# Will this change to a Trainium2 kernel pass its check?

The kernel runs 3 model parts in a row (eva02, sana, gemma270) on the 8 cores of one Trainium2 chip. It is written with Tile and Bass and kept as a source tree under src/, which a build step joins into one file. The check builds it, runs it in the instruction-level simulator with the race detector on, and compares the outputs with a reference. The source before the change passes.

## The change

~~~diff
--- a/src/sana/attend.py
+++ b/src/sana/attend.py
@@ -31,12 +31,10 @@
     for n in range(3):
         env.rows.open(c.ones, ar.bank(5 + n)[:, 0:CHUNK], "s_b_o", cols(n))
         nc.tensor.matmul(ar.bank(5 + n)[:, 0:CHUNK], c.ident, t["y"][:, cols(n)], start=False, stop=False)
-    spin(nc, s, ar, 4, c.ident, t["hT_s"][:].rearrange("p a b -> p (a b)")[:, 0:512], 8, [])
-def gather_states(env, s, t, free):
+    spin(nc, s, ar, 4, c.ident, t["hT_s"][:].rearrange("p a b -> p (a b)")[:, 0:512], 3, [])
+def gather_states(env, s, t):
     nc, ar, bd = env.nc, env.arena, t["bd"]
     ps = ar.bank(3)[:, 0:297].rearrange("p (j f) -> p j f", f=33)
-    for w in free:
-        s.pe.wait(*w)
     p = s.pe.sig(accumulate(nc, s, ar.bank(3)[:, 0:297], [(env.consts.ident, t["every"][:, r, :]) for r in range(8)]))
     got = []
     for q in range(4):
@@ -46,7 +44,7 @@
         for dst, src in ((bd[r, :, q * 32:q * 32 + 32], ps[r, :, 0:32]), (bd[r, :, 128 + q:129 + q], ps[r, :, 32:33])):
             n = lane.sig(nc.vector.tensor_copy(dst, src) if lane is s.dve else nc.scalar.copy(dst, src))
         got.append((lane, n))
-    spin(nc, s, ar, 4, env.consts.ident, t["hT_s"][:].rearrange("p a b -> p (a b)")[:, 0:512], 8, free)
+    spin(nc, s, ar, 4, env.consts.ident, t["hT_s"][:].rearrange("p a b -> p (a b)")[:, 0:512], 5, [])
     return got
 def mix(env, s, t, q, bd):
     nc, ar = env.nc, env.arena
--- a/src/sana/enter.py
+++ b/src/sana/enter.py
@@ -15,7 +15,7 @@
     norm.chunk(x[:, 0:128])
     norm.chunk(x[:, 512:1024], (s.dve, b))
     norm.finish()
-    spin(nc, s, ar, 7, env.consts.ident, t["hidT"][:, 0, 0:4, :].rearrange("p a b -> p (a b)"), 14, [])
+    spin(nc, s, ar, 7, env.consts.ident, t["hidT"][:, 0, 0:4, :].rearrange("p a b -> p (a b)"), 7, [])
     s.pe.wait(s.dve, b)
     for n in range(3):
         env.rows.open(env.consts.ones, ar.bank(n)[:, 0:CHUNK], "s_b_k", cols(n))
--- a/src/sana/layer.py
+++ b/src/sana/layer.py
@@ -1,19 +1,16 @@
 from src.common.ops import ADD
 from src.eva02 import hidden
 from src.gemma270 import cache, hand
-from src.common.warm import spin
 from src.sana import attend, enter, mlp
 from src.sana.config import CHUNK, cols
 def attention(env, s, t):
     q = attend.query(env, s, t)
     attend.open_residual(env, s, t)
-    free = cache.turn_keys(env, s, t, 2, [3, 4], lanes=(s.act, s.dve))
-    bd = attend.gather_states(env, s, t, free)
+    bd = attend.gather_states(env, s, t)
     env.stream.lift("states", s, s.pe, s.pe.n)
     mx = attend.mix(env, s, t, q, bd)
     norm = mlp.out_projection(env, s, t, mx)
-    free = cache.turn_keys(env, s, t, 3, [0, 1, 2])
-    mlp.second_norm(env, s, t, norm, free)
+    mlp.second_norm(env, s, t, norm)
     s.uses(*(t[n] for n in ("xh_s", "hT_s", "every", "qT", "bd", "mix_s", "mixT", "rden", "y")))
     s.uses(env.consts.half, env.vec_b.cols, env.rows.tile)
 def enter_section(env, t, ex, loads):
@@ -32,9 +29,9 @@
         nc.scalar.preload_act_table_set("gelu_apprx_tanh_and_others")
         up, down, x3 = [], [], mlp.keep_residual(env, s, t)
         own = mlp.up(env, s, t, 0, t["h2T_s"], up, (0, 1, 2), [], False)
-        spin(nc, s, env.arena, 4, env.consts.ident, t["h2T_s"][:, 0:4, :].rearrange("p a b -> p (a b)"), 3, [])
+        keys = [x for i in (2, 3) for x in cache.turn_keys(env, s, t, i, [6, 7], x3[1:], lanes=(s.dve,))]
         par = mlp.up(env, s, t, 1, t["h2T_s_par"], up, (3, 4, 5), [x3[2]], True)
-        done = mlp.down(env, s, t, 1, down, (6, 7, 0), par, False, [own[3]])
+        done = mlp.down(env, s, t, 1, down, (6, 7, 0), par, False, [own[3]] + keys)
         for n in range(3):
             lane = (s.dve, s.act, s.dve)[n]
             lane.wait(s.pe, done[n])
--- a/src/sana/mlp.py
+++ b/src/sana/mlp.py
@@ -17,11 +17,11 @@
     norm.finish()
     spin(nc, s, ar, 0, env.consts.ident, t["mixT"][:].rearrange("p a b -> p (a b)")[:, 0:512], 7, [])
     return norm
-def second_norm(env, s, t, norm, free):
+def second_norm(env, s, t, norm):
     nc, ar, xh, v = env.nc, env.arena, t["xh_s"], env.vec_b
     q = [norm.apply(xh[:, cols(n)], ar.bank(5 + n)[:, 0:CHUNK]) for n in range(3)]
     tiles = [(xh[:, k * 128:k * 128 + 128], q[k // 3], v("s_g_m", k), v("s_b_m", k), t["h2T_s"][:, k, :]) for k in range(9)]
-    got = Turner(nc, s, ar, env.consts.ident, tiles, [3, 4, 0, 1, 2], free, lanes=(s.act, s.dve)).all()
+    got = Turner(nc, s, ar, env.consts.ident, tiles, [3, 4, 0, 1, 2], lanes=(s.act, s.dve)).all()
     s.hold(*q[2], ar.pairs[2], ar.pairs[3])
     for i, bank in enumerate((3, 4, 0, 1, 2)):
         s.hold(*got[min(2 * i + 1, 8)], ar.pairs[bank // 2], t["h2T_s"])
--- a/src/schedule.py
+++ b/src/schedule.py
@@ -20,13 +20,12 @@
     st.add(gemma_loads.keys(g, 1))
     st.add(sana[:5])
     st.fence("stats")
-    st.add(sana[5:9])
+    st.add(sana[5:15])
+    st.fence("states")
+    st.add(sana[15:17])
     st.add(gemma_loads.keys(g, 2))
-    st.add(sana[9:12])
     st.add(gemma_loads.keys(g, 3))
-    st.add(sana[12:15])
-    st.fence("states")
-    st.add(sana[15:])
+    st.add(sana[17:])
     st.add(gemma_loads.weights(g))
 def run(env, outs):
     add_loads(env)
~~~

## Review

The change moves the two cache.turn_keys calls from attention into the MLP part of src/sana/layer.py, drops waits called free, shortens spins and reorders loads. The diff shows mlp.up on banks 0 to 2 and 3 to 5, mlp.down on 6, 7 and 0, and keep_residual returning x3. What does cache.turn_keys read, wait for, write and return, in src/gemma270/cache.py?

~~~text
$ cat -n src/gemma270/cache.py | sed -n '1,70p'
1	from src.gemma270.loads import KEY_TILES
2	def load_values(env, s, t, lane, n):
3	    nc = env.nc
4	    nc.sync.wait_ge(lane.sem, n)
5	    for b in range(2):
6	        src = env.ins["gemma270_v_past"][b, 0].rearrange("(p t) e -> p t e", p=128)
7	        for a in range(0, 17, 6):
8	            tiles = slice(a, min(a + 6, 17))
9	            nc.sync.dma_start(out=t["V"][:, b, tiles], in_=src[:, tiles]).then_inc(env.sem("values"), 16)
10	    s.uses(t["V"])
11	def turn_keys(env, s, t, i, banks, free=(), lanes=None):
12	    nc, ar = env.nc, env.arena
13	    b, t0, t1 = KEY_TILES[i]
14	    load, w = env.stream.take(s)
15	    lanes, read, n = lanes or (s.act,), {}, 0
16	    for j in range(2):
17	        for a in range(t0, t1, 4):
18	            z, bank, lane = min(a + 4, t1), banks[n % len(banks)], lanes[n % len(lanes)]
19	            for x in read.get(bank, free):
20	                s.pe.wait(*x)
21	            for k in range(a, z):
22	                v = nc.tensor.transpose(ar.bank16(bank)[:, (k - a) * 128:(k - a) * 128 + 128], w[:, k - t0, j * 128:j * 128 + 128], env.consts.ident)
23	            p = s.pe.sig(v)
24	            lane.wait(s.pe, p)
25	            dst, src = t["KT"][:, b, j, a * 128:z * 128], ar.bank16(bank)[:, 0:(z - a) * 128]
26	            read[bank] = [(lane, lane.sig(nc.scalar.copy(dst, src) if lane is s.act else nc.vector.tensor_copy(dst, src)))]
27	            n += 1
28	    env.stream.give(s, load, p)
29	    s.uses(t["KT"])
30	    return [x for r in read.values() for x in r]
~~~

The diff of src/sana/layer.py gave the calls around the moved code and x3[1:] as the list passed on. Which banks and waits do keep_residual, up, down and second_norm use in src/sana/mlp.py?

~~~text
$ cat -n src/sana/mlp.py | sed -n '1,80p'
1	from src.common.linear import accumulate
2	from src.common.norm import RowNorm
3	from src.common.ops import ADD, FN
4	from src.common.turn import Turner
5	from src.common.warm import spin
6	from src.sana.config import CHUNK, EPS, HIDDEN_TILES, cols, width
7	def out_projection(env, s, t, mx):
8	    nc, ar = env.nc, env.arena
9	    norm = RowNorm(env, s, "s_m", EPS)
10	    loads = [env.stream.take(s) for _ in range(3)]
11	    for n in range(3):
12	        pairs = [(t["mixT"][:, k, :], loads[k // 3][1][:, k % 3, cols(n)]) for k in range(9)]
13	        p = s.pe.sig(accumulate(nc, s, ar.bank(5 + n)[:, 0:CHUNK], pairs, True, mx))
14	        norm.chunk(ar.bank(5 + n)[:, 0:CHUNK], (s.pe, p))
15	    for n, _ in loads:
16	        env.stream.give(s, n, p)
17	    norm.finish()
18	    spin(nc, s, ar, 0, env.consts.ident, t["mixT"][:].rearrange("p a b -> p (a b)")[:, 0:512], 7, [])
19	    return norm
20	def second_norm(env, s, t, norm, free):
21	    nc, ar, xh, v = env.nc, env.arena, t["xh_s"], env.vec_b
22	    q = [norm.apply(xh[:, cols(n)], ar.bank(5 + n)[:, 0:CHUNK]) for n in range(3)]
23	    tiles = [(xh[:, k * 128:k * 128 + 128], q[k // 3], v("s_g_m", k), v("s_b_m", k), t["h2T_s"][:, k, :]) for k in range(9)]
24	    got = Turner(nc, s, ar, env.consts.ident, tiles, [3, 4, 0, 1, 2], free, lanes=(s.act, s.dve)).all()
25	    s.hold(*q[2], ar.pairs[2], ar.pairs[3])
26	    for i, bank in enumerate((3, 4, 0, 1, 2)):
27	        s.hold(*got[min(2 * i + 1, 8)], ar.pairs[bank // 2], t["h2T_s"])
28	def keep_residual(env, s, t):
29	    out = []
30	    for n in range(3):
31	        out.append((s.act, s.act.sig(env.nc.scalar.copy(t["x3"][:, cols(n)], env.arena.bank(5 + n)[:, 0:CHUNK]))))
32	    s.hold(*out[2], t["x3"])
33	    return out
34	def up(env, s, t, tile, src, loads, banks, free, give):
35	    nc, ar, v, got = env.nc, env.arena, env.vec_b, []
36	    for w in free:
37	        s.pe.wait(*w)
38	    for k in range(9):
39	        if k % 2 == 0 and len(loads) < 5:
40	            loads.append(env.stream.take(s))
41	        w = loads[k // 2][1][:, k % 2]
42	        for m in list(range(8)) + ([11, 8, 9, 10] if k == 8 else [8, 9, 10, 11]):
43	            p = width(m)
44	            ps = ar.bank(banks[m // 4])[0:p, m % 4 * 128:m % 4 * 128 + 128]
45	            x = nc.tensor.matmul(ps, w[:, m * 128:m * 128 + p], src[:, k, :], start=k == 0 and m % 4 == 0, stop=k == 8 and m in (3, 7, 10))
46	        n = s.pe.sig(x)
47	        if give and (k % 2 or k == 8):
48	            env.stream.give(s, loads[k // 2][0], n)
49	    s.act.wait(s.pe, n)
50	    for m in range(HIDDEN_TILES):
51	        p = width(m)
52	        ps = ar.bank(banks[m // 4])[0:p, m % 4 * 128:m % 4 * 128 + 128]
53	        a = s.act.sig(nc.scalar.activation(out=t["hidT_s"][0:p, tile, m, :], in_=ps, func=FN.Gelu_apprx_tanh, bias=v("s_b_mup", m)[0:p], scale=1.0))
54	        got.append((s.act, a))
55	    return got
56	def down(env, s, t, tile, loads, banks, hid, bias, free):
57	    nc, ar, done = env.nc, env.arena, {}
58	    for w in free:
59	        s.pe.wait(*w)
60	    for n in range(3):
61	        if bias:
62	            env.rows.open(env.consts.ones, ar.bank(banks[n])[:, 0:CHUNK], "s_b_mdown", cols(n))
63	    for k in range(HIDDEN_TILES):
64	        if k % 3 == 0 and len(loads) < 4:
65	            loads.append(env.stream.take(s))
66	        if hid:
67	            s.pe.wait(*hid[k])
68	        p = width(k)
69	        for n in range(3):
70	            x = nc.tensor.matmul(ar.bank(banks[n])[:, 0:CHUNK], t["hidT_s"][0:p, tile, k, :], loads[k // 3][1][0:p, k % 3, cols(n)], start=not bias and k == 0, stop=k == 11)
71	            if k == 11:
72	                done[n] = s.pe.sig(x)
73	    return done
~~~

In cache.py a fresh read dict per call means the first use of each bank waits for free, and the two moved calls both get banks 6 and 7 with free x3[1:]. Hazards: (a) call 3 overwriting bank 6 or 7 under call 2's DVE copy, (b) stream order or slots, (c) bank 3 in gather_states without free. Where are KEY_TILES and turn_keys used?

~~~text
$ grep -rnE 'KEY_TILES|turn_keys|def (take|give|lift|settle|fence|keys|weights)\b' src
src/sana/layer.py:10:    free = cache.turn_keys(env, s, t, 2, [3, 4], lanes=(s.act, s.dve))
src/sana/layer.py:15:    free = cache.turn_keys(env, s, t, 3, [0, 1, 2])
src/sana/enter.py:78:    cache.turn_keys(env, s, t, 1, [4, 5], lanes=(s.act,))
src/common/stream.py:15:    def fence(self, name):
src/common/stream.py:17:    def lift(self, name, s, lane, count):
src/common/stream.py:54:    def take(self, s):
src/common/stream.py:60:    def give(self, s, n, count):
src/common/stream.py:64:    def settle(self):
src/gemma270/cache.py:1:from src.gemma270.loads import KEY_TILES
src/gemma270/cache.py:11:def turn_keys(env, s, t, i, banks, free=(), lanes=None):
src/gemma270/cache.py:13:    b, t0, t1 = KEY_TILES[i]
src/gemma270/loads.py:2:KEY_TILES = ((0, 0, 9), (0, 9, 17), (1, 0, 9), (1, 9, 17))
src/gemma270/loads.py:3:def keys(g, i):
src/gemma270/loads.py:4:    b, t0, t1 = KEY_TILES[i]
src/gemma270/loads.py:6:def weights(g):
src/eva02/layer.py:22:        s.hold_all(cache.turn_keys(env, s, t, 0, [2, 3], lanes=(s.act, s.dve)), env.arena.pairs[1])
~~~

The lines read so far use lane.sig, lane.wait, hold, uses, bank and bank16 without their definitions. In which files of src/ are these defined?

~~~text
$ grep -rnE 'def (sig|wait|section|hold|uses|bank|bank16|pairs|spin|open)\b|class (Lane|Lanes|Arena|Stream|Section|Turner|RowNorm|Rows)' src
src/common/rowbias.py:12:    def wait(self, s):
src/common/rowbias.py:14:    def open(self, ones, out, key, cols, stop=False):
src/common/turn.py:2:class Turner:
src/common/norm.py:5:class RowNorm:
src/common/warm.py:1:def spin(nc, s, arena, bank, lhsT, rhs, n, ready):
src/common/arena.py:9:class Arena:
src/common/arena.py:23:    def bank(self, i):
src/common/arena.py:25:    def bank16(self, i):
src/common/stream.py:5:class Stream:
src/common/lanes.py:2:class Lane:
src/common/lanes.py:5:    def sig(self, inst):
src/common/lanes.py:9:    def wait(self, other, n):
src/common/lanes.py:15:class Section:
src/common/lanes.py:21:    def hold(self, lane, n, *tensors):
src/common/lanes.py:26:    def uses(self, *tensors):
src/common/lanes.py:36:class Lanes:
src/common/lanes.py:42:    def section(self, name):
src/eva02/mixing.py:11:    def open(self, ch, waits):
~~~

KEY_TILES[2] is (1, 0, 9), so six groups alternate banks 6 and 7 and the second call begins again on 6; its wait list is still open as hazard (a). What do sig, wait, section, hold and uses do in src/common/lanes.py, and does a wait cover more than its own semaphore?

~~~text
$ cat -n src/common/lanes.py | sed -n '1,80p'
1	from contextlib import contextmanager
2	class Lane:
3	    def __init__(self, eng, sem):
4	        self.eng, self.sem, self.n, self.seen = eng, sem, 0, {}
5	    def sig(self, inst):
6	        inst.then_inc(self.sem, 1)
7	        self.n += 1
8	        return self.n
9	    def wait(self, other, n):
10	        if n > self.seen.get(id(other), 0):
11	            self.seen[id(other)] = n
12	            self.eng.wait_ge(other.sem, n)
13	    def wait_dma(self, sem, n):
14	        self.eng.wait_ge(sem, n)
15	class Section:
16	    def __init__(self, nc, sems):
17	        self.pe, self.act, self.dve, self.pool = (
18	            Lane(e, s) for e, s in zip((nc.tensor, nc.scalar, nc.vector, nc.gpsimd), sems)
19	        )
20	        self.done, self.all, self.late, self.norm_read = {}, [], [], {}
21	    def hold(self, lane, n, *tensors):
22	        self.done.setdefault((lane.sem, n), []).extend(t[:] for t in tensors)
23	    def hold_all(self, waits, *tensors):
24	        for w in waits:
25	            self.hold(*w, *tensors)
26	    def uses(self, *tensors):
27	        self.all.extend(tensors)
28	    def close(self):
29	        for tensor, given in self.late:
30	            if not given():
31	                self.hold(self.pe, self.pe.n, tensor)
32	        lanes = [x for x in (self.pe, self.act, self.dve, self.pool) if x.n]
33	        for x in lanes:
34	            self.hold(x, x.n, *self.all)
35	        return self.done
36	class Lanes:
37	    def __init__(self, tc):
38	        self.tc = tc
39	        self.sets = [[tc.alloc_semaphore(f"{e}{i}") for e in ("pe", "act", "dve", "pool")] for i in range(2)]
40	        self.turn = 0
41	    @contextmanager
42	    def section(self, name):
43	        s = Section(self.tc.nc, self.sets[self.turn])
44	        self.turn ^= 1
45	        done = {}
46	        with self.tc.tile_critical(name=name, done=done):
47	            yield s
48	            done.update(s.close())
~~~

The grep placed take, give, fence, lift and settle in src/common/stream.py. Which waits does take put on the tensor engine, how are slots reused, and what order of takes is required?

~~~text
$ cat -n src/common/stream.py | sed -n '1,80p'
1	from src.common.arena import BF16, SLOTS, SLOT
2	class Load:
3	    def __init__(self, shape, parts):
4	        self.shape, self.parts = shape, parts
5	class Stream:
6	    def __init__(self, tc, arena):
7	        self.nc, self.arena = tc.nc, arena
8	        self.filled = [tc.alloc_semaphore(f"filled{i}") for i in range(SLOTS)]
9	        self.level = [0] * SLOTS
10	        self.slots = [arena.place(f"slot{i}", [128, SLOT // 2], BF16, "ring", i * SLOT) for i in range(SLOTS)]
11	        self.fences = {}
12	        self.loads, self.issued, self.taken, self.credit, self.target = [], 0, 0, {}, {}
13	    def add(self, loads):
14	        self.loads += loads
15	    def fence(self, name):
16	        self.fences[name] = len(self.loads)
17	    def lift(self, name, s, lane, count):
18	        del self.fences[name]
19	        self.pump(s, after=(lane, count))
20	    def slot(self, n):
21	        return self.slots[n % SLOTS]
22	    def view(self, n):
23	        shape = self.loads[n].shape
24	        size = 1
25	        for d in shape:
26	            size *= d
27	        flat = self.slot(n)[:, 0:size]
28	        if len(shape) == 1:
29	            return flat
30	        names = " ".join("abc"[:len(shape)])
31	        return flat.rearrange(f"p ({names}) -> p {names}", **dict(zip("abc", shape)))
32	    def pump(self, s, upto=None, after=None):
33	        if after:
34	            self.nc.sync.wait_ge(after[0].sem, after[1])
35	        while self.issued < min([upto or len(self.loads), len(self.loads), *self.fences.values()]):
36	            n = self.issued
37	            if n >= SLOTS:
38	                if n - SLOTS not in self.credit:
39	                    return
40	                lane, count = self.credit[n - SLOTS]
41	                if lane is not None:
42	                    self.nc.sync.wait_ge(lane.sem, count)
43	            view = self.view(n)
44	            for pick, src in self.loads[n].parts:
45	                self.nc.sync.dma_start(out=pick(view), in_=src).then_inc(self.filled[n % SLOTS], 16)
46	                self.level[n % SLOTS] += 16
47	            self.target[n] = self.level[n % SLOTS]
48	            s.hold(s.pe, max(s.pe.n, 1), self.slot(n))
49	            self.issued += 1
50	    def peek(self, n):
51	        return self.view(n)
52	    def landed(self, n):
53	        return self.filled[n % SLOTS], self.target[n]
54	    def take(self, s):
55	        n = self.taken
56	        self.taken += 1
57	        s.pe.wait_dma(self.filled[n % SLOTS], self.target[n])
58	        s.late.append((self.slot(n), lambda: n in self.credit))
59	        return n, self.view(n)
60	    def give(self, s, n, count):
61	        self.credit[n] = (s.pe, count)
62	        s.hold(s.pe, count, self.slot(n))
63	        self.pump(s)
64	    def settle(self):
65	        self.credit = {n: (None, 0) for n in self.credit}
66	def by_rows(src, k0, k1, pick=lambda v: v, cols=None, step=1):
67	    src = src[:, :] if cols is None else src[:, cols]
68	    out = []
69	    for k in range(k0, k1, step):
70	        n = min(step, k1 - k)
71	        part = src[k * 128:(k + n) * 128, :].rearrange("(k p) c -> p k c", k=n)
72	        out.append((lambda v, a=k - k0, b=k - k0 + n: pick(v)[:, a:b], part))
73	    return out
~~~

The change reorders the load list and moves the states fence. What is the whole load order in src/schedule.py around it, and in what order do the sections run?

~~~text
$ cat -n src/schedule.py | sed -n '1,80p'
1	from src.common import exchange
2	from src.common.outputs import Gathered
3	from src.eva02 import layer as eva02_layer
4	from src.eva02 import loads as eva02_loads
5	from src.eva02 import plan as eva02_plan
6	from src.gemma270 import layer as gemma_layer
7	from src.gemma270 import loads as gemma_loads
8	from src.gemma270 import plan as gemma_plan
9	from src.sana import layer as sana_layer
10	from src.sana import loads as sana_loads
11	from src.sana import plan as sana_plan
12	def add_loads(env):
13	    e, s, g = (lambda n: env.ins["eva02_" + n]), (lambda n: env.ins["sana_" + n]), (lambda n: env.ins["gemma270_" + n])
14	    eva, sana, st = eva02_loads.loads(e), sana_loads.loads(s), env.stream
15	    st.add(eva[:1])
16	    st.fence("start")
17	    st.add(eva[1:10])
18	    st.add(gemma_loads.keys(g, 0))
19	    st.add(eva[10:])
20	    st.add(gemma_loads.keys(g, 1))
21	    st.add(sana[:5])
22	    st.fence("stats")
23	    st.add(sana[5:9])
24	    st.add(gemma_loads.keys(g, 2))
25	    st.add(sana[9:12])
26	    st.add(gemma_loads.keys(g, 3))
27	    st.add(sana[12:15])
28	    st.fence("states")
29	    st.add(sana[15:])
30	    st.add(gemma_loads.weights(g))
31	def run(env, outs):
32	    add_loads(env)
33	    t = env.arena.place_all(eva02_plan.PLAN | sana_plan.PLAN | gemma_plan.plan())
34	    y0, y1 = (Gathered(env, f"y{i}", t[n], w, outs[i]) for i, (n, w) in enumerate((("y", 1024), ("y1", 1152))))
35	    with exchange.opened(env.tc, t, [y0.rows, y1.rows]) as cc:
36	        ex = exchange.Exchange(env.tc, cc)
37	        sana_layer.enter_section(env, t, ex, eva02_layer.run(env, t, ex))
38	        y0.send(ex)
39	        sana_layer.attention_section(env, t, ex)
40	        y0.store(ex)
41	        sana_layer.mlp_sections(env, t, ex)
42	        y1.send(ex)
43	        y1.store(ex)
44	        gemma_layer.attention_section(env, t, ex)
45	        gemma_layer.mlp_sections(env, t, ex, outs[2])
~~~

The grep placed bank and bank16 in src/common/arena.py. Do bank(6) and bank16(6) share the same bytes, and which pairs hold banks 6 and 7?

~~~text
$ cat -n src/common/arena.py | sed -n '1,40p'
1	from concourse import mybir
2	F32, BF16 = mybir.dt.float32, mybir.dt.bfloat16
3	SLOT, SLOTS = 7168, 14
4	SIZES = {"consts": 6656, "rows": 5120, "cache": 34816, "land": 19520, "work": 46272, "ring": SLOTS * SLOT}
5	REGIONS, TOTAL = {}, 0
6	for _name, _size in SIZES.items():
7	    REGIONS[_name] = (TOTAL, _size)
8	    TOTAL += _size
9	class Arena:
10	    def __init__(self, nc, ctx):
11	        self.nc, self.base = nc, -(-nc.sbuf_base // 64) * 64
12	        ctx.enter_context(nc.sbuf_tensor("arena", [128, TOTAL + 64], mybir.dt.uint8))
13	        self.pairs = [ctx.enter_context(nc.psum_tensor(f"pair{i}", [128, 1024], F32)) for i in range(4)]
14	    def place(self, name, shape, dtype, region, at):
15	        size = mybir.dt.size(dtype)
16	        for n in shape[1:]:
17	            size *= n
18	        start, length = REGIONS[region]
19	        assert at % 32 == 0 and at + size <= length, (name, region, at, size, length)
20	        return self.nc.alloc_sbuf_tensor_at(name, shape, dtype, offset=self.base + start + at)
21	    def place_all(self, plan):
22	        return {n: self.place(n, *p) for n, p in plan.items()}
23	    def bank(self, i):
24	        return self.pairs[i // 2][:, i % 2 * 512:i % 2 * 512 + 512]
25	    def bank16(self, i):
26	        return self.bank(i).bitcast(BF16)
~~~

The change takes the waits named free out of gather_states and leaves bank 3 written after query. Which banks do query, open_residual, gather_states and mix use in src/sana/attend.py, and which waits stand before each?

~~~text
$ cat -n src/sana/attend.py | sed -n '1,80p'
1	from src.common.linear import accumulate
2	from src.common.ops import ADD, FN, MAX, MULT
3	from src.common.turn import Turner
4	from src.common.warm import spin
5	from src.sana.config import CHUNK, DEN_EPS, TILES, cols
6	def query(env, s, t):
7	    nc, ar, v = env.nc, env.arena, env.vec_b
8	    loads = [env.stream.take(s) for _ in range(3)]
9	    got = []
10	    for m in range(9):
11	        ps = ar.bank(m // 4)[:, m % 4 * 128:m % 4 * 128 + 128]
12	        w = accumulate(nc, s, ps, [(loads[k // 3][1][:, k % 3, m * 128:m * 128 + 128], t["hT_s"][:, k, :]) for k in range(TILES)])
13	        if m % 4 < 3 and m < 8:
14	            continue
15	        p = s.pe.sig(w)
16	        lane = (s.act, s.dve)[m // 4 % 2]
17	        lane.wait(s.pe, p)
18	        for i in range(m // 4 * 4, m + 1):
19	            src = ar.bank(m // 4)[:, i % 4 * 128:i % 4 * 128 + 128]
20	            if lane is s.act:
21	                x = nc.scalar.activation(out=t["qT"][:, i, :], in_=src, func=FN.Relu, bias=v("s_b_q", i), scale=1.0)
22	            else:
23	                x = nc.vector.tensor_scalar(out=t["qT"][:, i, :], in0=src, scalar1=v("s_b_q", i), scalar2=0.0, op0=ADD, op1=MAX)
24	            got.append((lane, lane.sig(x)))
25	    for n, _ in loads:
26	        env.stream.give(s, n, p)
27	    return got
28	def open_residual(env, s, t):
29	    nc, ar, c = env.nc, env.arena, env.consts
30	    env.rows.wait(s)
31	    for n in range(3):
32	        env.rows.open(c.ones, ar.bank(5 + n)[:, 0:CHUNK], "s_b_o", cols(n))
33	        nc.tensor.matmul(ar.bank(5 + n)[:, 0:CHUNK], c.ident, t["y"][:, cols(n)], start=False, stop=False)
34	    spin(nc, s, ar, 4, c.ident, t["hT_s"][:].rearrange("p a b -> p (a b)")[:, 0:512], 8, [])
35	def gather_states(env, s, t, free):
36	    nc, ar, bd = env.nc, env.arena, t["bd"]
37	    ps = ar.bank(3)[:, 0:297].rearrange("p (j f) -> p j f", f=33)
38	    for w in free:
39	        s.pe.wait(*w)
40	    p = s.pe.sig(accumulate(nc, s, ar.bank(3)[:, 0:297], [(env.consts.ident, t["every"][:, r, :]) for r in range(8)]))
41	    got = []
42	    for q in range(4):
43	        lane = (s.dve, s.act)[q // 2]
44	        lane.wait(s.pe, p)
45	        r = slice(q * 32, q * 32 + 32)
46	        for dst, src in ((bd[r, :, q * 32:q * 32 + 32], ps[r, :, 0:32]), (bd[r, :, 128 + q:129 + q], ps[r, :, 32:33])):
47	            n = lane.sig(nc.vector.tensor_copy(dst, src) if lane is s.dve else nc.scalar.copy(dst, src))
48	        got.append((lane, n))
49	    spin(nc, s, ar, 4, env.consts.ident, t["hT_s"][:].rearrange("p a b -> p (a b)")[:, 0:512], 8, free)
50	    return got
51	def mix(env, s, t, q, bd):
52	    nc, ar = env.nc, env.arena
53	    for w in bd:
54	        s.pe.wait(*w)
55	    ready = []
56	    for b in range(3):
57	        ps = ar.bank(b)[:, 0:396].rearrange("p (j f) -> p j f", f=132)
58	        for w in (q[3], q[7], q[8])[b:b + 1]:
59	            s.pe.wait(*w)
60	        for j in range(3):
61	            s.pe.wait(*q[3 * b + j])
62	            v = nc.tensor.matmul(ps[:, j], t["qT"][:, 3 * b + j, :], t["bd"][:, 3 * b + j, :], start=True, stop=True)
63	        p = s.pe.sig(v)
64	        s.dve.wait(s.pe, p)
65	        rd = t["rden"][:, b].rearrange("p (j h) -> p j h", h=4)
66	        n = s.dve.sig(nc.vector.tensor_scalar(out=rd, in0=ps[:, :, 128:132], scalar1=DEN_EPS, scalar2=None, op0=ADD))
67	        s.dve.wait(s.dve, n)
68	        n = s.dve.sig(nc.vector.reciprocal(out=rd, in_=rd))
69	        s.dve.wait(s.dve, n)
70	        out = t["mix_s"][:, cols(b)].rearrange("p (j h e) -> p j h e", j=3, h=4)
71	        src = ps[:, :, 0:128].rearrange("p j (h e) -> p j h e", h=4)
72	        ready.append((s.dve, s.dve.sig(nc.vector.tensor_tensor(out=out, in0=src, in1=rd.unsqueeze(3).to_broadcast([128, 3, 4, 32]), op=MULT))))
73	    tiles = [(t["mix_s"][:, k * 128:k * 128 + 128], ready[k // 3], None, None, t["mixT"][:, k, :]) for k in range(9)]
74	    return Turner(nc, s, ar, env.consts.ident, tiles, [3, 4], bd, lanes=(s.act, s.dve)).all()
~~~

bank16(6) is a bitcast of bank(6), in pairs[3]; Lane.wait skips a count already seen and take waits only on filled. So nothing read orders call 3's transposes after call 2's last copies. How many loads do the lists of src/sana/loads.py hold, so that the take order can be checked?

~~~text
$ cat -n src/sana/loads.py | sed -n '1,50p'
1	from src.common.stream import Load, by_rows
2	def three(w, u):
3	    return Load((3, 1152), by_rows(w, 3 * u, 3 * u + 3))
4	def loads(g):
5	    out = [three(g(n), u) for n in ("w_k", "w_v", "w_q", "w_o") for u in range(3)]
6	    for k in range(0, 9, 2):
7	        n = min(2, 9 - k)
8	        out.append(Load((n, 1440), by_rows(g("w_mup"), k, k + n)))
9	    out += [three(g("w_mdown"), u) for u in range(3)]
10	    w = g("w_mdown")
11	    out.append(Load((3, 1152), by_rows(w, 9, 11) + [(lambda v: v[0:32, 2], w[1408:1440, :])]))
12	    return out
~~~

Take order must equal load order, and the reordering puts both key loads behind sana[15:17]. How many stream.take calls does src/sana/enter.py make, which banks does it leave read at its end, and which holds cover bank 3?

~~~text
$ cat -n src/sana/enter.py | sed -n '1,80p'
1	from src.common.norm import RowNorm
2	from src.common.ops import FN
3	from src.common.turn import Turner
4	from src.common.warm import spin
5	from src.eva02.hidden import add_partner, residual
6	from src.gemma270 import cache, hand
7	from src.sana.config import CHUNK, EPS, cols
8	def first_norm(env, s, t, last, x2):
9	    nc, ar, x, xh, v = env.nc, env.arena, t["y"], t["xh_s"], env.vec_b
10	    norm = RowNorm(env, s, "s_a", EPS)
11	    a = residual(env, s, t, last, 0, x2)
12	    norm.chunk(x[:, 0:512], (s.dve, a))
13	    b = residual(env, s, t, last, 1, x2)
14	    s.hold(s.dve, b, x)
15	    norm.chunk(x[:, 0:128])
16	    norm.chunk(x[:, 512:1024], (s.dve, b))
17	    norm.finish()
18	    spin(nc, s, ar, 7, env.consts.ident, t["hidT"][:, 0, 0:4, :].rearrange("p a b -> p (a b)"), 14, [])
19	    s.pe.wait(s.dve, b)
20	    for n in range(3):
21	        env.rows.open(env.consts.ones, ar.bank(n)[:, 0:CHUNK], "s_b_k", cols(n))
22	    s.act.wait(s.dve, a)
23	    c = s.act.sig(nc.scalar.copy(x[:, 1024:1152], x[:, 0:128]))
24	    s.hold(s.act, c, x)
25	    before = [(s.act, s.act.n), (s.dve, s.dve.n)]
26	    q = [norm.apply(xh[:, i * 256:i * 256 + 256], x[:, i * 256:i * 256 + 256]) for i in range(4)]
27	    tiles = [(xh[:, k % 8 * 128:k % 8 * 128 + 128], q[k % 8 // 2], v("s_g_a", k), v("s_b_a", k), t["hT_s"][:, k, :]) for k in range(9)]
28	    return Turner(nc, s, ar, env.consts.ident, tiles, [6, 7, 3], before, lanes=(s.act, s.dve)).all()
29	def keys_values(env, s, t, h):
30	    nc, ar, c = env.nc, env.arena, env.consts
31	    done, banks = [], {0: (0, 1, 2), 1: (3, 4, 5)}
32	    for i, key in enumerate(("s_b_k", "s_b_v")):
33	        if i:
34	            s.pe.wait(*h[8])
35	            for n in range(3):
36	                env.rows.open(c.ones, ar.bank(banks[i][n])[:, 0:CHUNK], key, cols(n))
37	        for u in range(3):
38	            load, w = env.stream.take(s)
39	            for k in range(3):
40	                s.pe.wait(*h[u * 3 + k])
41	                for n in range(3):
42	                    v = nc.tensor.matmul(ar.bank(banks[i][n])[:, 0:CHUNK], t["hT_s"][:, u * 3 + k, :], w[:, k, cols(n)], start=False, stop=u * 3 + k == 8)
43	                    if u * 3 + k == 8:
44	                        done.append(s.pe.sig(v))
45	            env.stream.give(s, load, done[-1] if u == 2 else s.pe.sig(v))
46	    got = []
47	    for n in range(3):
48	        s.act.wait(s.pe, done[n])
49	        k_read = s.act.sig(nc.scalar.activation(out=t["kk"][:, cols(n)], in_=ar.bank(banks[0][n])[:, 0:CHUNK], func=FN.Relu))
50	    for n in range(3):
51	        s.dve.wait(s.pe, done[3 + n])
52	        out = t["vv"][:, n * 12:n * 12 + 12, 0:32]
53	        got.append(s.dve.sig(nc.vector.tensor_copy(out, ar.bank(banks[1][n])[:, 0:CHUNK].rearrange("p (a b) -> p a b", b=32))))
54	    s.hold(s.act, k_read - 1, ar.pairs[0])
55	    s.hold(s.act, k_read, ar.pairs[1])
56	    s.hold(s.dve, got[0], ar.pairs[1])
57	    s.hold(s.dve, got[2], ar.pairs[2])
58	    return got
59	def state(env, s, t, v_ready):
60	    nc, ar = env.nc, env.arena
61	    s.pe.wait(s.act, s.act.n)
62	    s.pe.wait(s.pool, s.pool.n)
63	    ps = ar.bank(6)[:, 0:297].rearrange("p (j f) -> p j f", f=33)
64	    for j in range(9):
65	        s.pe.wait(s.dve, v_ready[j // 3])
66	        for q in range(4):
67	            v = nc.tensor.matmul(ps[q * 32:q * 32 + 32, j], t["kk"][:, j * 128 + q * 32:j * 128 + q * 32 + 32], t["vv"][:, 4 * j + q, :], start=True, stop=True)
68	    p = s.pe.sig(v)
69	    s.dve.wait(s.pe, p)
70	    s.hold(s.dve, s.dve.sig(nc.vector.tensor_copy(t["state"][:], ar.bank(6)[:, 0:297])), t["state"], ar.pairs[3])
71	def run(env, s, t, last):
72	    nc = env.nc
73	    x2 = add_partner(env, s, t)
74	    s.pool.wait(s.pe, last[1])
75	    s.pool.sig(nc.gpsimd.memset(t["vv"][:, :, 32:33], 1.0))
76	    s.pool.sig(nc.gpsimd.memset(t["bd"][:], 0.0))
77	    hand.prepare(env, s, t)
78	    cache.turn_keys(env, s, t, 1, [4, 5], lanes=(s.act,))
79	    h = first_norm(env, s, t, last, x2)
80	    s.hold_all(h[-3:], t["hT_s"])
~~~

src/sana/loads.py gives 12 attention, 5 up and 4 down loads, matching the take order; enter.py takes 6 of them and holds pairs 0 to 3. Load order also touches the keys and weights lists in src/gemma270/loads.py, and the take order counts one load per keys call. How many loads does keys return, and is its shape the one that turn_keys indexes?

~~~text
$ cat -n src/gemma270/loads.py | sed -n '1,25p'
1	from src.common.stream import Load, by_rows
2	KEY_TILES = ((0, 0, 9), (0, 9, 17), (1, 0, 9), (1, 9, 17))
3	def keys(g, i):
4	    b, t0, t1 = KEY_TILES[i]
5	    return [Load((t1 - t0, 256), [(lambda v: v, g("k_past")[b, 0].rearrange("(p t) e -> p t e", p=128)[:, t0:t1, :])])]
6	def weights(g):
7	    out = [Load((n, 1024), by_rows(g("w_q"), k, k + n)) for k, n in ((0, 3), (3, 2))]
8	    out.append(Load((2, 5, 256), [x for i, n in enumerate(("w_k", "w_v")) for x in by_rows(g(n), 0, 5, lambda v, i=i: v[:, i], step=5)]))
9	    out += [Load((n, 640), by_rows(g("w_o"), k, k + n, step=2)) for k, n in ((0, 5), (5, 3))]
10	    out.append(Load((2, 5, 256), [x for i, n in enumerate(("w_gate", "w_up")) for x in by_rows(g(n), 0, 5, lambda v, i=i: v[:, i], step=5)]))
11	    out.append(Load((2, 640), by_rows(g("w_down"), 0, 2, step=2)))
12	    return out
~~~

keys returns one load per call, so take order matches load order. Hazard (a) stays unguarded on cache.py lines 15 to 26: call 3 begins on bank 6 without waiting for the vector engine. Does the changed kernel fail on that?

## Verdict

1. The change moves turn_keys 2 and 3 into s_up, both on banks 6 and 7, vector copies, free x3[1:]; it reorders loads and shortens spins.
2. Before, call 2 used banks 3 and 4, call 3 banks 0 to 2, and call 2's returned waits went to gather_states.
3. Now, by cache.py lines 15 to 26, KEY_TILES[2] = (1, 0, 9) gives three groups for each of two j, six groups alternating 6, 7. Group 4 (bank 6) and group 5 (bank 7) are copied last. Inside the call the tensor engine waits at most for groups 2 and 3. Call 3 starts with a new read dict, so bank 6 waits only for x3[1:], Act copies already seen, which lanes.py line 10 skips. stream.take waits on filled, give only on the sync queue. Transposes of call 3 therefore overwrite bank 6, then 7, unordered with the vector copies; down's wait on keys comes later.
4. Closed: take order matches load order (6, 3, 3, 5, keys, keys, 4). Bank 3 in gather_states has no earlier user in the section, and enter.py lines 54 to 57 hold it. KT is listed by uses.
5. The weightiest risk fires: a data race in PSUM bank 6.

Forecast: data race.

## The check

~~~text
tile_stack_eva02_sana_gemma270.py: 47 modules, 1813 lines
E   concourse.bass_interp.WorkerRaceCondition: Worker process crashed during simulation: 1 (exit code 1), 2 (exit code 1), 3 (exit code 1), 4 (exit code 1), 5 (exit code 1), 6 (exit code 1), 7 (exit code 1), 8 (exit code 1)
E   Worker 1 raised bass_rust.PsumBankConflict: PSUM bank conflict (core 0): DVE READ(pair3) and the earlier PE WRITE(pair3) both use PSUM bank 6, partitions 0-31, and nothing orders them: the earlier instruction is PE instruction #1171 and engine DVE is only synchronized with PE instructions through #1167. Two engines may not access one 2048-byte PSUM bank within the same 32-partition quadrant at the same time, reads included and whether or not their bytes overlap (here partitions 0-127 on PE and 0-127 on DVE): the bank is one single-ported RAM per partition and the hardware does not arbitrate. On trn2 the NEFF runs to completion and NRT reports TRAINIUM_NC_ERROR_TYPE_PSUM_COLLISION (NRT_EXEC_COMPLETED_WITH_ERR, code 1004), a colliding read can return corrupted data and a colliding Activation or DVE write is mostly dropped; measured for every pairing of a PE write, an Activation read or write and a DVE read or write in one block, clean across quadrants and across banks. Order the two with a semaphore wait, or put them on different banks. (neuron-cc's scheduler fences such pairs, in 
E   Prior Instruction I-7187 :  PE Matmult out=[dt.bfloat16@pair3_set+256:[[2048, 128], [1, 128]]] in=[dt.bfloat16@timed_kernel/tables_b_109_set:[[384, 128], [1, 128]], dt.bfloat16@timed_kernel/slot6_100_set+512:[[3584, 128], [1, 128]]] start_tensor_calc=True stop_tensor_calc=True is_transpose=True tile_size=(128, 128) tile_position=(0, 0)  layer=timed_kernel
E   Current Instruction I-7179 : DVE TensorCopy wait:S[pe1]>=117 out=[dt.bfloat16@timed_kernel/KT_201_set+7040:[[8704, 128], [1, 512]]] in=[dt.bfloat16@pair3_set:[[2048, 128], [1, 512]]]  update:S[dve1]++1 layer=timed_kernel
E   Prior WRITE AP: PhysicalAccessPattern(ap=[[2048, 128], [1, 128]], offset=256, dtype=dt.bfloat16, dynamic_ap_info=None, memref='pair3', memsetref='pair3_set', shape_register=None, bass_ap=None)
E   Current READ AP: PhysicalAccessPattern(ap=[[2048, 128], [1, 512]], offset=0, dtype=dt.bfloat16, dynamic_ap_info=None, memref='pair3', memsetref='pair3_set', shape_register=None, bass_ap=None)
E   Prior Instruction Traceback:
E     File "test_sim_stack_eva02_sana_gemma270.py", line 1161, in test_tile_stack_eva02_sana_gemma270
E       _rtest()
E     File "test_sim_stack_eva02_sana_gemma270.py", line 867, in test_tile_stack_eva02_sana_gemma270
E       _ret = tile_stack_eva02_sana_gemma270_kernel(tc, ins, outs)
E     File "src/main.py:17, in tile_stack_eva02_sana_gemma270_kernel
E       schedule__run(common_env__Env(tc, common_arena__Arena(tc.nc, ctx), ins), outs)
E     File "src/schedule.py:40, in schedule__run
E       sana_layer__mlp_sections(env, t, ex)
E     File "src/sana/layer.py:32, in sana_layer__mlp_sections
E       keys = [x for i in (2, 3) for x in gemma270_cache__turn_keys(env, s, t, i, [6, 7], x3[1:], lanes=(s.dve,))]
E     File "src/gemma270/cache.py:22, in gemma270_cache__turn_keys
E       v = nc.tensor.transpose(ar.bank16(bank)[:, (k - a) * 128:(k - a) * 128 + 128], w[:, k - t0, j * 128:j * 128 + 128], env.consts.ident)
E   Current Instruction Traceback:
E     File "test_sim_stack_eva02_sana_gemma270.py", line 1161, in test_tile_stack_eva02_sana_gemma270
E       _rtest()
E     File "test_sim_stack_eva02_sana_gemma270.py", line 867, in test_tile_stack_eva02_sana_gemma270
E       _ret = tile_stack_eva02_sana_gemma270_kernel(tc, ins, outs)
E     File "src/main.py:17, in tile_stack_eva02_sana_gemma270_kernel
E       schedule__run(common_env__Env(tc, common_arena__Arena(tc.nc, ctx), ins), outs)
E     File "src/schedule.py:40, in schedule__run
E       sana_layer__mlp_sections(env, t, ex)
E     File "src/sana/layer.py:32, in sana_layer__mlp_sections
E       keys = [x for i in (2, 3) for x in gemma270_cache__turn_keys(env, s, t, i, [6, 7], x3[1:], lanes=(s.dve,))]
E     File "src/gemma270/cache.py:26, in gemma270_cache__turn_keys
E       read[bank] = [(lane, lane.sig(nc.scalar.copy(dst, src) if lane is s.act else nc.vector.tensor_copy(dst, src)))]
E   (The other workers' errors are in this exception's `raised`, and on stderr.)
1 failed
~~~

## Finding the cause

The output answers yes: a PsumBankConflict on bank 6 between the transpose of src/gemma270/cache.py line 22 and the vector copy of line 26, both from src/sana/layer.py line 32. Does the check pass once the second call waits for the last copies that the first returns?

The message names a vector copy into KT reading the first 512 bf16 columns, half of bank 6 (pair3 offset 0), and a later-traced tensor-engine transpose writing bank 6 at offset 256, with nothing ordering them. Both come from src/sana/layer.py line 32. turn_keys 2 makes six groups on banks 6 and 7, the last two copied by the vector engine from 6 and 7. Its returned waits are only collected for mlp.down. turn_keys 3 starts with a new read dict in src/gemma270/cache.py line 15, so line 19 gives it free, which is x3[1:], two scalar-engine copies long since waited for. The transposes of line 22 then write bank 6 while the copy of line 26 may still read. The change's list comprehension, handing x3[1:] to both calls, set it off.

~~~diff
--- a/src/sana/layer.py
+++ b/src/sana/layer.py
@@ -29,7 +29,8 @@
         nc.scalar.preload_act_table_set("gelu_apprx_tanh_and_others")
         up, down, x3 = [], [], mlp.keep_residual(env, s, t)
         own = mlp.up(env, s, t, 0, t["h2T_s"], up, (0, 1, 2), [], False)
-        keys = [x for i in (2, 3) for x in cache.turn_keys(env, s, t, i, [6, 7], x3[1:], lanes=(s.dve,))]
+        keys = cache.turn_keys(env, s, t, 2, [6, 7], x3[1:], lanes=(s.dve,))
+        keys = cache.turn_keys(env, s, t, 3, [6, 7], keys, lanes=(s.dve,))
         par = mlp.up(env, s, t, 1, t["h2T_s_par"], up, (3, 4, 5), [x3[2]], True)
         done = mlp.down(env, s, t, 1, down, (6, 7, 0), par, False, [own[3]] + keys)
         for n in range(3):
~~~

The check likely passes: the second call's first transpose waits for the first call's last vector copies from banks 6 and 7, and mlp.down waits for the second call's last copies, which come later on the same engine. Takes, loads and the moved work stay as the change set them.

~~~text
tile_stack_eva02_sana_gemma270.py: 47 modules, 1814 lines
Relative error of output 0 in the simulator: 4.780e-03
Relative error of output 1 in the simulator: 4.270e-03
Relative error of output 2 in the simulator: 5.732e-03
1 passed
~~~

## Why

In src/sana/layer.py the change gives turn_keys calls 2 and 3 the same PSUM banks, 6 and 7, and the same free list, x3[1:]. In src/gemma270/cache.py each call starts an empty read dict, so call 3's first transposes on these banks had no wait for call 2's last vector copies out of them. The changed kernel ended in PsumBankConflict: a PE transpose and a DVE copy on bank 6, unordered. Passing call 2's returned waits to call 3 as its free list made the check pass; the runs do not isolate bank 7.

In this kernel, turn_keys calls 2 and 3 held on separate banks before the change, failed on shared banks with a free list that left out call 2's last copies, and held on shared banks once call 3 waited for those copies.

Read before the verdict: src/gemma270/cache.py:1-70, src/sana/mlp.py:1-80, src/common/lanes.py:1-80, src/common/stream.py:1-80, src/schedule.py:1-80, src/common/arena.py:1-40, src/sana/attend.py:1-80, src/sana/loads.py:1-50, src/sana/enter.py:1-80, src/gemma270/loads.py:1-25.
